# Will this change to a Trainium2 kernel pass its check?

The kernel runs 3 model parts in a row (electra, cnx2, lstm) on the 8 cores of one Trainium2 chip. It is written with Tile and Bass and kept as a source tree under src/, which a build step joins into one file. The check builds it, runs it in the instruction-level simulator with the race detector on, and compares the outputs with a reference. The source before the change passes.

## The change

~~~diff
--- a/src/common/stream.py
+++ b/src/common/stream.py
@@ -25,10 +25,10 @@
                 self.start(s, self.env.nc.gpsimd, load, sem, LOADED * len(group))
     def start(self, s, eng, load, sem, count):
         eng.dma_start(out=load.dst, in_=load.src).then_inc(sem, LOADED)
-        self.here.setdefault(load.name, {})[sem.num] = (sem, count)
+        self.here.setdefault(load.name, []).append((sem, count))
         s.done_at.setdefault((sem, count), []).append(self.env.arena[load.name][:])
     def hold(self, engine, *names, first=None):
         for name in names:
-            for sem, count in [*self.here[name].values()][:first]:
+            for sem, count in self.here[name][:first]:
                 engine.wait_ge(sem, count)
 
--- a/src/electra/ffn.py
+++ b/src/electra/ffn.py
@@ -28,10 +28,11 @@
     tables.warm(env, s, Act.Gelu_apprx_tanh)
     for line, m in evac:
         line.hold(nc.tensor, m)
-    env.stream.hold(nc.tensor, "e_brow", "e_wup")
+    env.stream.hold(nc.tensor, "e_brow")
     done = []
     for g in range(4):
         bank = s.take(BANKS[g])
+        env.stream.hold(nc.tensor, "e_wup", first=g + 1)
         for i in range(GROUP):
             m, ps = GROUP * g + i, bank[:, 128 * i:128 * i + KEEP]
             nc.tensor.matmul(ps, lhsT=a["e_brow"][:, 128 * m:128 * m + 128], rhs=a["ones"][:, 0:KEEP], start=True, stop=False)
@@ -50,8 +51,8 @@
 def down(env, s, hid):
     nc, a, vec, pe, pool = env.nc, env.arena, env.arena["e_vec"], s.pe, s.pool
     parts = []
-    env.stream.hold(nc.tensor, "e_wdown")
     for half in range(2):
+        env.stream.hold(nc.tensor, "e_wdown", first=half + 1)
         ps = s.take((0, half))[0:KEEP, 0:HALF]
         for k in range(16):
             if half == 0 and k % GROUP == 0:
--- a/src/electra/loads.py
+++ b/src/electra/loads.py
@@ -19,7 +19,7 @@
     a, ins = env.arena, env.ins
     up = ins["electra_w_up"].rearrange("(k p) c -> p k c", p=128)
     return [Load("e_wo", a["e_wo"][:], ins["electra_w_o"].rearrange("(h e) d -> e h d", e=64)),
-            *[Load("e_wup", a["e_wup"][:, :, 1024 * h:1024 * h + 1024], up[:, :, 1024 * h:1024 * h + 1024]) for h in range(2)]]
+            *[Load("e_wup", a["e_wup"][:, :, 512 * g:512 * g + 512], up[:, :, 512 * g:512 * g + 512]) for g in range(4)]]
 def residual(env):
     x, res, pid = env.ins["electra_x"], env.arena["e_res"], env.pid["sp"]
     return [Load("e_res", res[0:WIN - HALO, :], x[bass.ds(pid * B_ROWS + 253, WIN - HALO), :]),
@@ -27,5 +27,5 @@
             Load("e_res", res[WIN:KEEP, :], x[bass.ds(pid * A_ROWS, A_ROWS), :])]
 def third(env):
     a, down = env.arena, env.ins["electra_w_down"].rearrange("(k p) c -> p k c", p=128)
-    return [Load("e_wdown", a["e_wdown"][:, 8 * h:8 * h + 8, :], down[:, 8 * h:8 * h + 8, :]) for h in range(2)]
+    return [Load("e_wdown", a["e_wdown"][:, :, 256 * h:256 * h + 256], down[:, :, 256 * h:256 * h + 256]) for h in range(2)]
 
~~~

## Review

The diff replaces a dictionary keyed by semaphore number with a list in Stream.start and lets hold take a prefix of it. The first hunk changes src/common/stream.py: how are semaphores chosen for each group of loads, and in which order are the entries of one name appended?

~~~text
$ cat -n src/common/stream.py | sed -n '1,60p'
1	RING = 12
2	LOADED = 16
3	class Load:
4	    def __init__(self, name, dst, src):
5	        self.name, self.dst, self.src = name, dst, src
6	class Stream:
7	    def __init__(self, env):
8	        self.env, self.at, self.own, self.here = env, 0, 0, {}
9	        self.ring = [env.tc.alloc_semaphore(f"load{i}") for i in range(RING)]
10	    def issue(self, s, loads, queue=None, gate=None):
11	        eng = queue or self.env.nc.sync
12	        if gate and loads:
13	            gate[0].hold(eng, gate[1])
14	        for load in loads:
15	            slot, turn = self.at % RING, self.at // RING
16	            self.at += 1
17	            if turn:
18	                eng.wait_ge(self.ring[slot], LOADED * turn)
19	            self.start(s, eng, load, self.ring[slot], LOADED * (turn + 1))
20	    def issue_pool(self, s, *groups):
21	        for group in groups:
22	            self.own += 1
23	            sem = self.env.tc.alloc_semaphore(f"pload{self.own}")
24	            for load in group:
25	                self.start(s, self.env.nc.gpsimd, load, sem, LOADED * len(group))
26	    def start(self, s, eng, load, sem, count):
27	        eng.dma_start(out=load.dst, in_=load.src).then_inc(sem, LOADED)
28	        self.here.setdefault(load.name, {})[sem.num] = (sem, count)
29	        s.done_at.setdefault((sem, count), []).append(self.env.arena[load.name][:])
30	    def hold(self, engine, *names, first=None):
31	        for name in names:
32	            for sem, count in [*self.here[name].values()][:first]:
33	                engine.wait_ge(sem, count)
~~~

Lines 10-19 give each ring load the next of 12 semaphores and, for a reused slot, a wait for the preceding turn on the issuing engine; lines 20-25 give one group a shared semaphore with the total count. Where are the changed load lists second and third, and the names e_wup and e_wdown, issued, held, placed and read?

~~~text
$ grep -rnE 'e_wup|e_wdown|issue\(|issue_pool|loads\.|\bsecond\(|\bthird\(|done_at|stream\.(here|hold|start)' src
src/electra/rows.py:14:    env.stream.hold(nc.gpsimd, "e_res", "e_vec")
src/electra/rows.py:37:    env.stream.hold(nc.tensor, "e_wo")
src/electra/plan.py:5:    ("e_wup", (128, 4, 2048), BF16), ("e_wdown", (128, 16, D), BF16),
src/electra/ffn.py:31:    env.stream.hold(nc.tensor, "e_brow", "e_wup")
src/electra/ffn.py:39:                mm = nc.tensor.matmul(ps, lhsT=a["e_wup"][:, k, 128 * m:128 * m + 128], rhs=a["e_nT"][:, k, :], start=False, stop=k == 3)
src/electra/ffn.py:46:    s.done(pe, pe.n, "e_wup", "e_brow", "e_nT")
src/electra/ffn.py:53:    env.stream.hold(nc.tensor, "e_wdown")
src/electra/ffn.py:59:            mm = nc.tensor.matmul(ps, lhsT=a["e_hid"][:, k, :], rhs=a["e_wdown"][:, k, HALF * half:HALF * half + HALF], start=k == 0, stop=k == 15)
src/electra/ffn.py:67:    s.done(pe, pe.n, "e_hid", "e_wdown")
src/electra/loads.py:18:def second(env):
src/electra/loads.py:22:            *[Load("e_wup", a["e_wup"][:, :, 1024 * h:1024 * h + 1024], up[:, :, 1024 * h:1024 * h + 1024]) for h in range(2)]]
src/electra/loads.py:28:def third(env):
src/electra/loads.py:30:    return [Load("e_wdown", a["e_wdown"][:, 8 * h:8 * h + 8, :], down[:, 8 * h:8 * h + 8, :]) for h in range(2)]
src/electra/qkv.py:8:    pe, act, dve, hold = s.pe, s.act, s.dve, env.stream.hold
src/cnx2/layer.py:8:        env.stream.issue(s, [loads.pop(0) for _ in range(min(n, len(loads)))], gate=(mail.arrived, mail.arrived.n))
src/cnx2/ffn.py:44:    env.stream.hold(nc.tensor, f"c_wdown{b}")
src/cnx2/prepare.py:20:    env.stream.hold(nc.tensor, f"c_wup{b}")
src/schedule.py:15:    x, small = eloads.first(env)
src/schedule.py:16:    issue(s, x)
src/schedule.py:17:    issue(s, small, queue=env.nc.scalar)
src/schedule.py:21:    env.stream.issue_pool(s, eloads.rows(env), columns.loads(env, "e_stage", eloads.vectors(env)), cloads.small(env, 0), cloads.small(env, 1), lloads.state(env))
src/schedule.py:22:    env.stream.hold(env.nc.sync, "e_wv")
src/schedule.py:23:    issue(s, eloads.second(env) + eloads.third(env))
src/schedule.py:25:    issue(s, eloads.residual(env) + cloads.weights(env, 0) + cloads.weights(env, 1) + lloads.w_back(env)[0:36] + lloads.initial(env))
src/schedule.py:33:    env.stream.issue_pool(s, lloads.w_back(env, "pool")[36:])
src/schedule.py:36:    return lloads.w_in(env) + lloads.mlp_small(env) + lloads.mlp(env)
src/common/lines.py:13:        self.env, self.done_at, self.board, self.credit = env, done, {}, {}
src/common/lines.py:17:        self.done_at.setdefault((line.sem, mark), []).extend(whole)
src/common/lines.py:21:                self.done_at.setdefault((line.sem, line.n), [])
src/common/stream.py:10:    def issue(self, s, loads, queue=None, gate=None):
src/common/stream.py:20:    def issue_pool(self, s, *groups):
src/common/stream.py:29:        s.done_at.setdefault((sem, count), []).append(self.env.arena[load.name][:])
src/common/columns.py:13:    env.stream.hold(nc.tensor, stage)
src/lstm/layer.py:22:    env.stream.issue(s, [loads.pop(0) for _ in range(6)], gate=s.board["y1all1"][0])
src/lstm/layer.py:28:            env.stream.issue(s, [loads.pop(0) for _ in range(min(LOADS[i], len(loads)))], gate=(rec.mails[i % 2].arrived, rec.arrived[i + 1]))
src/lstm/layer.py:51:        env.stream.hold(nc.tensor, "l_bin", "l_win", "l_wback")
src/lstm/prepare.py:6:    env.stream.hold(nc.gpsimd, "l_h0")
src/lstm/prepare.py:18:    env.stream.hold(nc.vector, "l_c0")
src/lstm/prepare.py:26:    env.stream.hold(nc.tensor, "l_wmup")
src/lstm/post.py:29:        self.env.stream.hold(self.nc.gpsimd, "l_bo")
(43 lines in all)
~~~

Line 23 of src/schedule.py issues second and third, and names such as e_vec, l_bin and l_wback are held elsewhere. Hazard named: two more ring loads shift later slots and turns. From schedule.py:15-33: which loads come in which order, on which queues, and what is held between them?

~~~text
$ cat -n src/schedule.py | sed -n '1,60p'
1	from src.cnx2 import layer as cnx2
2	from src.cnx2 import loads as cloads
3	from src.cnx2 import prepare as cprep
4	from src.common import columns, constants, exchange
5	from src.common.lines import section
6	from src.common.map import place
7	from src.electra import attend, ffn, leave, qkv, rows
8	from src.electra import loads as eloads
9	from src.lstm import layer as lstm
10	from src.lstm import loads as lloads
11	from src.lstm import prepare
12	from src.lstm import rows as lrows
13	def electra(env, s):
14	    issue = env.stream.issue
15	    x, small = eloads.first(env)
16	    issue(s, x)
17	    issue(s, small, queue=env.nc.scalar)
18	    constants.build(env, s, 3072)
19	    exchange.hello(env, s)
20	    env.read_core_index("pool")
21	    env.stream.issue_pool(s, eloads.rows(env), columns.loads(env, "e_stage", eloads.vectors(env)), cloads.small(env, 0), cloads.small(env, 1), lloads.state(env))
22	    env.stream.hold(env.nc.sync, "e_wv")
23	    issue(s, eloads.second(env) + eloads.third(env))
24	    env.read_core_index("sp")
25	    issue(s, eloads.residual(env) + cloads.weights(env, 0) + cloads.weights(env, 1) + lloads.w_back(env)[0:36] + lloads.initial(env))
26	    qkv.run(env, s)
27	    attend.run(env, s)
28	    rows.between(env, s)
29	    marks = rows.mix_out(env, s)
30	    hid = ffn.up(env, s, marks)
31	    cprep.cols(env, s, 1, (2, 0))
32	    prepare.initial(env, s, (2, 1))
33	    env.stream.issue_pool(s, lloads.w_back(env, "pool")[36:])
34	    cprep.diagonals(env, s, 0, 3, 7)
35	    leave.turn(env, s, ffn.down(env, s, hid))
36	    return lloads.w_in(env) + lloads.mlp_small(env) + lloads.mlp(env)
37	def run(env):
38	    place(env.arena)
39	    constants.identity(env)
40	    with section(env, "main") as s:
41	        left = electra(env, s)
42	        cnx2.run(env, s, left)
43	        posts = lstm.run(env, s, left)
44	        banks = [b[:] for b in env.arena.banks]
45	        for line in (s.pe, s.act, s.dve):
46	            s.done(line, line.n, *banks)
47	    leave.store(env)
48	    lrows.store(env)
49	    for p in posts:
50	        p.store()
~~~

The grep printed src/electra/loads.py:18-30 as the home of both changed lists. Hazard named: which destination bytes each piece fills, and how many loads stand before it in the ring. How many loads do first, second, residual and third return, in which order?

~~~text
$ cat -n src/electra/loads.py | sed -n '1,40p'
1	from concourse import bass
2	from src.common.stream import Load
3	from src.electra.config import A_ROWS, B_ROWS, HALO, KEEP, WIN
4	def first(env):
5	    a, ins = env.arena, env.ins
6	    x = ins["electra_x"].rearrange("(t p) d -> p t d", p=128)
7	    kp = lambda n: ins[f"electra_w_{n}"].rearrange("(k p) c -> p k c", p=128)
8	    return [Load("e_x", a["e_x"][:, 0:2, :], x[:, 0:2, :]), Load("e_x", a["e_x"][:, 2:5, :], x[:, 2:5, :])], [
9	        Load("e_wqk", a["e_wqk"][:, :, 0:64], kp("q")), Load("e_wqk", a["e_wqk"][:, :, 64:128], kp("k")), Load("e_wv", a["e_wv"][:], kp("v")),
10	        *[Load("e_bqk", a["e_bqk"][64 * i:64 * i + 64, :], ins[f"electra_b_{n}"].unsqueeze(1)) for i, n in enumerate("qk")],
11	        Load("e_bv", a["e_bv"][:], ins["electra_b_v"].unsqueeze(1))]
12	def vectors(env):
13	    return [env.ins[f"electra_{n}"] for n in ("g_a", "b_a", "g_m", "b_m")]
14	def rows(env):
15	    a, ins = env.arena, env.ins
16	    out = [Load("e_vec", a["e_vec"][:, i, :], ins[f"electra_{n}"].partition_broadcast(KEEP)) for i, n in enumerate(("b_o", "g_a", "b_a", "b_down", "g_m", "b_m"))]
17	    return out + [Load("e_brow", a["e_brow"][0:1, :], ins["electra_b_up"].unsqueeze(0))]
18	def second(env):
19	    a, ins = env.arena, env.ins
20	    up = ins["electra_w_up"].rearrange("(k p) c -> p k c", p=128)
21	    return [Load("e_wo", a["e_wo"][:], ins["electra_w_o"].rearrange("(h e) d -> e h d", e=64)),
22	            *[Load("e_wup", a["e_wup"][:, :, 1024 * h:1024 * h + 1024], up[:, :, 1024 * h:1024 * h + 1024]) for h in range(2)]]
23	def residual(env):
24	    x, res, pid = env.ins["electra_x"], env.arena["e_res"], env.pid["sp"]
25	    return [Load("e_res", res[0:WIN - HALO, :], x[bass.ds(pid * B_ROWS + 253, WIN - HALO), :]),
26	            Load("e_res", res[WIN - HALO:WIN, :], x[bass.ds((pid * B_ROWS + 304) % 640, HALO), :]),
27	            Load("e_res", res[WIN:KEEP, :], x[bass.ds(pid * A_ROWS, A_ROWS), :])]
28	def third(env):
29	    a, down = env.arena, env.ins["electra_w_down"].rearrange("(k p) c -> p k c", p=128)
30	    return [Load("e_wdown", a["e_wdown"][:, 8 * h:8 * h + 8, :], down[:, 8 * h:8 * h + 8, :]) for h in range(2)]
~~~

The grep printed src/electra/ffn.py:31, 39, 53 and 59 as holds and readers of e_wup and e_wdown. Hazard named: a matmul in group g or half that reads columns whose load is not yet waited for. Which columns does each iteration read, with which GROUP and HALF?

~~~text
$ cat -n src/electra/ffn.py | sed -n '1,75p'
1	from concourse import mybir
2	from concourse.alu_op_type import AluOpType as Op
3	from src.common import tables
4	from src.common.heat import heat, transpose
5	from src.electra.config import D, KEEP
6	from src.electra.rows import normalize
7	Act = mybir.ActivationFunctionType
8	HALF = D // 2
9	GROUP = 4
10	BANKS = ((3, 0), (3, 1), (1, 0), (1, 1))
11	def up(env, s, marks):
12	    nc, a, ident, col, pe, act, dve = env.nc, env.arena, env.arena["ident"], env.arena["col_a"], s.pe, s.act, s.dve
13	    evac = []
14	    heat(env, s.take((1, 0)), 5)
15	    s.need(nc.scalar, "col_a")
16	    for k in range(4):
17	        bank = (1 + k // 2, k % 2)
18	        ps = s.take(bank)[:, 0:KEEP]
19	        dve.hold(nc.tensor, marks[k])
20	        m = pe(transpose(env, ps, a["e_nx"][:, 128 * k:128 * k + 128], ident[0:KEEP, 0:KEEP]))
21	        if k % 2:
22	            pe.hold(nc.scalar, m)
23	            evac.append((act, act(nc.scalar.activation(a["e_nT"][:, k, :], ps, Act.Identity, bias=col[:, 4 + k:5 + k], scale=col[:, k:k + 1]))))
24	        else:
25	            pe.hold(nc.vector, m)
26	            evac.append((dve, dve(nc.vector.tensor_scalar(out=a["e_nT"][:, k, :], in0=ps, scalar1=col[:, k:k + 1], scalar2=col[:, 4 + k:5 + k], op0=Op.mult, op1=Op.add))))
27	        s.give(bank, *evac[k])
28	    tables.warm(env, s, Act.Gelu_apprx_tanh)
29	    for line, m in evac:
30	        line.hold(nc.tensor, m)
31	    env.stream.hold(nc.tensor, "e_brow", "e_wup")
32	    done = []
33	    for g in range(4):
34	        bank = s.take(BANKS[g])
35	        for i in range(GROUP):
36	            m, ps = GROUP * g + i, bank[:, 128 * i:128 * i + KEEP]
37	            nc.tensor.matmul(ps, lhsT=a["e_brow"][:, 128 * m:128 * m + 128], rhs=a["ones"][:, 0:KEEP], start=True, stop=False)
38	            for k in range(4):
39	                mm = nc.tensor.matmul(ps, lhsT=a["e_wup"][:, k, 128 * m:128 * m + 128], rhs=a["e_nT"][:, k, :], start=False, stop=k == 3)
40	        mark = pe(mm)
41	        pe.hold(nc.scalar, mark)
42	        src = bank.rearrange("p (i c) -> p i c", i=GROUP)[:, :, 0:KEEP]
43	        done.append(act(nc.scalar.activation(a["e_hid"][:, GROUP * g:GROUP * g + GROUP, :], src, Act.Gelu_apprx_tanh)))
44	        s.give(BANKS[g], act, done[g])
45	    tables.warm(env, s, Act.Sqrt)
46	    s.done(pe, pe.n, "e_wup", "e_brow", "e_nT")
47	    s.done(act, act.n, "e_nT")
48	    s.done(dve, dve.n, "e_nT")
49	    return done
50	def down(env, s, hid):
51	    nc, a, vec, pe, pool = env.nc, env.arena, env.arena["e_vec"], s.pe, s.pool
52	    parts = []
53	    env.stream.hold(nc.tensor, "e_wdown")
54	    for half in range(2):
55	        ps = s.take((0, half))[0:KEEP, 0:HALF]
56	        for k in range(16):
57	            if half == 0 and k % GROUP == 0:
58	                s.act.hold(nc.tensor, hid[k // GROUP])
59	            mm = nc.tensor.matmul(ps, lhsT=a["e_hid"][:, k, :], rhs=a["e_wdown"][:, k, HALF * half:HALF * half + HALF], start=k == 0, stop=k == 15)
60	        parts.append((ps, pe(mm)))
61	    s.note("e_weights_free", (pe, pe.n))
62	    marks = normalize(env, s, parts, "e_x1")
63	    s.dve.hold(nc.gpsimd, marks[-1])
64	    m = pool(nc.gpsimd.tensor_tensor(out=a["e_y0"][:], in0=a["e_nx"][:], in1=vec[:, 4, :], op=Op.mult))
65	    pool.hold(nc.gpsimd, m)
66	    s.note("e_y0", (pool, pool(nc.gpsimd.tensor_tensor(out=a["e_y0"][:], in0=a["e_y0"][:], in1=vec[:, 5, :], op=Op.add))))
67	    s.done(pe, pe.n, "e_hid", "e_wdown")
68	    s.done(s.act, s.act.n, "e_hid", "e_mv")
69	    s.done(s.dve, s.dve.n, "e_t", "e_stats", "e_mv", "e_nx")
70	    s.done(pool, pool.n, "e_vec", "e_bias", "e_x1", "e_nx", "e_y0")
71	    return marks
~~~

ffn.py:36-39 with GROUP 4 reads columns 512g to 512g+511 in group g, matching the new e_wup pieces; HALF columns at line 59 match if D is 512. Counting loads.py gives e_x 0-1, small 2-7, e_wo 8, e_wup 9-12, e_wdown 13-14. schedule.py:38 calls place from common.map: where do these tiles lie, and beside whom?

~~~text
$ cat -n src/common/map.py | sed -n '1,60p'
1	from src.cnx2 import plan as cnx2
2	from src.common import constants
3	from src.common.arena import TOTAL
4	from src.electra import plan as electra
5	from src.lstm import plan as lstm
6	def place(a):
7	    small = a.stack(0, constants.PLAN + cnx2.CONSTS + cnx2.SHARED + lstm.CONSTS)
8	    weights = a.stack(small, electra.WEIGHTS)
9	    assert a.stack(small, lstm.MLP + lstm.POST_ROWS) <= weights
10	    kept = a.stack(weights, electra.KEPT + cnx2.MAIL + cnx2.KEPT)
11	    state = a.stack(kept, lstm.STATE)
12	    bridge = a.stack(state, electra.CONSTS + electra.BRIDGE)
13	    work = max(a.stack(bridge, electra.FRONT), a.stack(bridge, electra.BACK), a.stack(state, cnx2.WORK))
14	    cweights = a.stack(work, cnx2.WEIGHTS)
15	    assert a.stack(work, lstm.POST) <= cweights
16	    end = a.stack(cweights, lstm.RECUR + lstm.STORED)
17	    assert end <= TOTAL
~~~

The grep printed src/electra/qkv.py:8, which aliases hold from the stream. Hazard named: a prefix of the list that is no longer the prefix of the dictionary. Which names are held in qkv.py, with which first, before which readers?

~~~text
$ cat -n src/electra/qkv.py | sed -n '1,50p'
1	from concourse import mybir
2	from concourse.alu_op_type import AluOpType as Op
3	from src.common.heat import heat, transpose
4	from src.electra.config import TILES
5	Act = mybir.ActivationFunctionType
6	def run(env, s):
7	    nc, a, ident = env.nc, env.arena, env.arena["ident"]
8	    pe, act, dve, hold = s.pe, s.act, s.dve, env.stream.hold
9	    copied, made = [], []
10	    def turn(t):
11	        hold(nc.tensor, "e_x", first=1 if t < 2 else None)
12	        ps = s.take((t % 2, 0))
13	        for k in range(4):
14	            mm = transpose(env, ps[:, 128 * k:128 * k + 128], a["e_x"][:, t, 128 * k:128 * k + 128], ident[:])
15	        mark = pe(mm)
16	        out, src = a["e_xT"][:, :, 128 * t:128 * t + 128], ps[:, 0:512].rearrange("p (k c) -> p k c", k=4)
17	        if t % 2 == 0:
18	            pe.hold(nc.vector, mark)
19	            copied.append((dve, dve(nc.vector.tensor_copy(out=out, in_=src))))
20	        else:
21	            pe.hold(nc.scalar, mark)
22	            copied.append((act, act(nc.scalar.activation(out, src, Act.Copy))))
23	        s.give((t % 2, 0), *copied[t])
24	    def qkv(t):
25	        copied[t][0].hold(nc.tensor, copied[t][1])
26	        cols = slice(128 * t, 128 * t + 128)
27	        qk, v = a.banks[2][:, t // 4, 128 * (t % 4):128 * (t % 4) + 128], a.banks[3][:, 0, 64 * t:64 * t + 64]
28	        for k in range(4):
29	            nc.tensor.matmul(qk, lhsT=a["e_wqk"][:, k, :], rhs=a["e_xT"][:, k, cols], start=k == 0, stop=k == 3)
30	        for k in range(4):
31	            mm = nc.tensor.matmul(v, lhsT=a["e_xT"][:, k, cols], rhs=a["e_wv"][:, k, :], start=k == 0, stop=k == 3)
32	        made.append(pe(mm))
33	    def keep(cols, i, mark):
34	        width = cols.stop - cols.start
35	        pe.hold(nc.vector, mark)
36	        m = dve(nc.vector.tensor_scalar(out=a["e_qT"][:, cols], in0=a.banks[2][0:64, i, 0:width], scalar1=a["e_bqk32"][0:64, :], scalar2=0.125, op0=Op.add, op1=Op.mult))
37	        dve.hold(nc.scalar, m)
38	        s.give((2, i), act, act(nc.scalar.activation(a["e_kT"][:, cols], a.banks[2][64:128, i, 0:width], Act.Identity, bias=a["e_bqk32"][64:128, :])))
39	        return m
40	    turn(0)
41	    hold(nc.tensor, "e_wqk", "e_wv")
42	    for t in range(TILES):
43	        if t + 1 < TILES:
44	            turn(t + 1)
45	        qkv(t)
46	    hold(nc.vector, "e_bqk", "e_bv")
47	    s.note("e_bv32", (dve, dve(nc.vector.tensor_copy(out=a["e_bv32"][:], in_=a["e_bv"][:]))))
48	    dve.hold(nc.vector, dve(nc.vector.tensor_copy(out=a["e_bqk32"][:], in_=a["e_bqk"][:])))
49	    keep(slice(0, 512), 0, made[3])
50	    m = keep(slice(512, 640), 1, made[4])
~~~

qkv.py:11 takes first=1 of e_x, whose two loads sit on ring slots 0 and 1, so list and dictionary give the same prefix there. map.py:9 lays the lstm MLP tiles over the electra weights. Hazard named: another prefix that now covers fewer semaphores. Which calls pass first, or read done_at, e_weights_free or the ring?

~~~text
$ grep -rnE 'first=|e_weights_free|\.ring|\.here|done_at|hold\(.*l_w|hold = |stream = |issue\(|Load\(' src
src/electra/ffn.py:61:    s.note("e_weights_free", (pe, pe.n))
src/electra/loads.py:8:    return [Load("e_x", a["e_x"][:, 0:2, :], x[:, 0:2, :]), Load("e_x", a["e_x"][:, 2:5, :], x[:, 2:5, :])], [
src/electra/loads.py:9:        Load("e_wqk", a["e_wqk"][:, :, 0:64], kp("q")), Load("e_wqk", a["e_wqk"][:, :, 64:128], kp("k")), Load("e_wv", a["e_wv"][:], kp("v")),
src/electra/loads.py:10:        *[Load("e_bqk", a["e_bqk"][64 * i:64 * i + 64, :], ins[f"electra_b_{n}"].unsqueeze(1)) for i, n in enumerate("qk")],
src/electra/loads.py:11:        Load("e_bv", a["e_bv"][:], ins["electra_b_v"].unsqueeze(1))]
src/electra/loads.py:16:    out = [Load("e_vec", a["e_vec"][:, i, :], ins[f"electra_{n}"].partition_broadcast(KEEP)) for i, n in enumerate(("b_o", "g_a", "b_a", "b_down", "g_m", "b_m"))]
src/electra/loads.py:17:    return out + [Load("e_brow", a["e_brow"][0:1, :], ins["electra_b_up"].unsqueeze(0))]
src/electra/loads.py:21:    return [Load("e_wo", a["e_wo"][:], ins["electra_w_o"].rearrange("(h e) d -> e h d", e=64)),
src/electra/loads.py:22:            *[Load("e_wup", a["e_wup"][:, :, 1024 * h:1024 * h + 1024], up[:, :, 1024 * h:1024 * h + 1024]) for h in range(2)]]
src/electra/loads.py:25:    return [Load("e_res", res[0:WIN - HALO, :], x[bass.ds(pid * B_ROWS + 253, WIN - HALO), :]),
src/electra/loads.py:26:            Load("e_res", res[WIN - HALO:WIN, :], x[bass.ds((pid * B_ROWS + 304) % 640, HALO), :]),
src/electra/loads.py:27:            Load("e_res", res[WIN:KEEP, :], x[bass.ds(pid * A_ROWS, A_ROWS), :])]
src/electra/loads.py:30:    return [Load("e_wdown", a["e_wdown"][:, 8 * h:8 * h + 8, :], down[:, 8 * h:8 * h + 8, :]) for h in range(2)]
src/electra/qkv.py:8:    pe, act, dve, hold = s.pe, s.act, s.dve, env.stream.hold
src/electra/qkv.py:11:        hold(nc.tensor, "e_x", first=1 if t < 2 else None)
src/cnx2/layer.py:8:        env.stream.issue(s, [loads.pop(0) for _ in range(min(n, len(loads)))], gate=(mail.arrived, mail.arrived.n))
src/cnx2/loads.py:9:    return [Load(f"c_wup{b}", a[f"c_wup{b}"][:], ins[f"cnx2_w_up{b}"].rearrange("(k p) c -> p k c", p=128)),
src/cnx2/loads.py:10:            Load(f"c_wdown{b}", a[f"c_wdown{b}"][:], ins[f"cnx2_w_down{b}"].rearrange("(m p) c -> p m c", p=128))]
src/schedule.py:16:    issue(s, x)
src/schedule.py:17:    issue(s, small, queue=env.nc.scalar)
src/schedule.py:23:    issue(s, eloads.second(env) + eloads.third(env))
src/schedule.py:25:    issue(s, eloads.residual(env) + cloads.weights(env, 0) + cloads.weights(env, 1) + lloads.w_back(env)[0:36] + lloads.initial(env))
src/common/lines.py:13:        self.env, self.done_at, self.board, self.credit = env, done, {}, {}
src/common/lines.py:17:        self.done_at.setdefault((line.sem, mark), []).extend(whole)
src/common/lines.py:21:                self.done_at.setdefault((line.sem, line.n), [])
src/common/stream.py:8:        self.env, self.at, self.own, self.here = env, 0, 0, {}
src/common/stream.py:9:        self.ring = [env.tc.alloc_semaphore(f"load{i}") for i in range(RING)]
src/common/stream.py:10:    def issue(self, s, loads, queue=None, gate=None):
src/common/stream.py:18:                eng.wait_ge(self.ring[slot], LOADED * turn)
src/common/stream.py:19:            self.start(s, eng, load, self.ring[slot], LOADED * (turn + 1))
src/common/stream.py:28:        self.here.setdefault(load.name, {})[sem.num] = (sem, count)
src/common/stream.py:29:        s.done_at.setdefault((sem, count), []).append(self.env.arena[load.name][:])
src/common/stream.py:30:    def hold(self, engine, *names, first=None):
src/common/stream.py:32:            for sem, count in [*self.here[name].values()][:first]:
src/common/columns.py:7:        out.append(Load(stage, env.arena[stage][row:row + n, :], v.rearrange("(n c) -> n c", c=128)))
src/common/env.py:11:        self.stream = Stream(self)
src/lstm/layer.py:22:    env.stream.issue(s, [loads.pop(0) for _ in range(6)], gate=s.board["y1all1"][0])
src/lstm/layer.py:28:            env.stream.issue(s, [loads.pop(0) for _ in range(min(LOADS[i], len(loads)))], gate=(rec.mails[i % 2].arrived, rec.arrived[i + 1]))
src/lstm/layer.py:51:        env.stream.hold(nc.tensor, "l_bin", "l_win", "l_wback")
src/lstm/prepare.py:26:    env.stream.hold(nc.tensor, "l_wmup")
(51 lines in all)
~~~

schedule.py:40 opens section from src/common/lines.py, whose lines 13-21 handle the done_at that Stream.start fills under (sem, count). Hazard named: done_at keys or whole-tile release that the finer loads could upset. What does section do with each (sem, count) entry, and does a wait for an earlier count change anything?

~~~text
$ cat -n src/common/lines.py | sed -n '1,75p'
1	from contextlib import contextmanager
2	class Line:
3	    def __init__(self, tc, name, step=1, fresh=False):
4	        self.sem, self.step, self.n, self.name = tc.alloc_semaphore(name, fresh=fresh), step, 0, name
5	    def __call__(self, inst):
6	        inst.then_inc(self.sem, self.step)
7	        self.n += self.step
8	        return self.n
9	    def hold(self, engine, mark):
10	        engine.wait_ge(self.sem, mark)
11	class Section:
12	    def __init__(self, env, done):
13	        self.env, self.done_at, self.board, self.credit = env, done, {}, {}
14	        self.pe, self.act, self.dve, self.pool = env.lines
15	    def done(self, line, mark, *names):
16	        whole = [self.env.arena[n][:] if isinstance(n, str) else self.env.arena.pair_of(n) for n in names]
17	        self.done_at.setdefault((line.sem, mark), []).extend(whole)
18	    def close_lines(self):
19	        for line in (*self.env.lines, *self.env.transfers):
20	            if line.n:
21	                self.done_at.setdefault((line.sem, line.n), [])
22	    def note(self, name, *marks):
23	        self.board[name] = marks
24	    def need(self, engine, *names):
25	        for name in names:
26	            for line, mark in self.board[name]:
27	                line.hold(engine, mark)
28	    def meet(self, *engines):
29	        for engine in engines:
30	            for line in self.env.lines:
31	                line.hold(engine, line.n)
32	    def give(self, bank, line, mark):
33	        self.credit[bank] = (line, mark)
34	    def take(self, bank):
35	        if bank in self.credit:
36	            line, mark = self.credit.pop(bank)
37	            line.hold(self.env.nc.tensor, mark)
38	        return self.env.arena.banks[bank[0]][:, bank[1], :]
39	@contextmanager
40	def section(env, name):
41	    done = {}
42	    with env.tc.tile_critical(name=name, done=done):
43	        sec = Section(env, done)
44	        yield sec
45	        sec.close_lines()
~~~

The grep shows qkv.py:11 as the sole old first= call, and lines.py:15-21 merely lists whole tiles per (sem, count). map.py:8-13 stacks WEIGHTS, KEPT, FRONT and BACK of the electra plan; the first grep printed e_wup and e_wdown at src/electra/plan.py:5. Which bytes do e_wup, e_wdown, e_res and e_x share, and with which widths?

~~~text
$ cat -n src/electra/plan.py | sed -n '1,40p'
1	from src.common.arena import BF16, F32
2	from src.electra.config import D, E, HEADS, KEEP
3	WEIGHTS = [
4	    ("e_wqk", (128, 4, 128), BF16), ("e_wv", (128, 4, 64), BF16), ("e_wo", (64, HEADS, D), BF16),
5	    ("e_wup", (128, 4, 2048), BF16), ("e_wdown", (128, 16, D), BF16),
6	    ("e_brow", (128, 2048), BF16),
7	]
8	CONSTS = [
9	    ("e_bqk", (128, 1), BF16), ("e_bqk32", (128, 1), F32), ("e_bv", (64, 1), BF16), ("e_bv32", (64, 1), F32),
10	    ("e_vec", (KEEP, 6, D), BF16),
11	    ("e_res", (KEEP, D), BF16), ("e_stage", (16, 128), BF16), ("col_a", (128, 16), F32),
12	]
13	BRIDGE = [
14	    ("e_mixT", (64, 648), BF16), ("e_mixR", (64, HEADS, KEEP), BF16), ("e_x1", (KEEP, D), F32), ("e_bias", (KEEP, D), F32), ("e_mv", (KEEP, 8), F32),
15	]
16	FRONT = [
17	    ("e_x", (128, 5, D), BF16), ("e_xT", (128, 4, 640), BF16), ("e_qT", (64, 640), BF16), ("e_kT", (64, 640), BF16),
18	    ("e_v", (128, 5, E), BF16), ("e_p", (128, 2, 640), BF16), ("e_pT", (128, 2, 5, 128), BF16), ("e_max", (128, 8), F32), ("e_sum", (128, 8), F32),
19	]
20	BACK = [
21	    ("e_t", (KEEP, D), F32), ("e_stats", (KEEP, 24), F32), ("e_nx", (KEEP, D), BF16),
22	    ("e_nT", (128, 4, KEEP), BF16), ("e_hid", (128, 16, KEEP), BF16),
23	]
24	KEPT = [("e_y0", (KEEP, D), BF16), ("e_y0all", (KEEP, HEADS, D), BF16)]
~~~

The grep showed src/lstm/layer.py:22 and 28 issuing gated loads and line 51 holding l_wback, a name with many loads. Hazard named: later loads over the electra weights, and ring turns that wait behind a gate. What do these lines wait for, and in which order?

~~~text
$ cat -n src/lstm/layer.py | sed -n '1,60p'
1	from concourse import mybir
2	from src.common import tables
3	from src.common.exchange import Mail
4	from src.common.heat import heat
5	from src.lstm import prepare, rows
6	from src.lstm.config import GROUP, SLOTS, STEPS
7	from src.lstm.post import Post
8	from src.lstm.recur import Recurrence
9	Act = mybir.ActivationFunctionType
10	PLAN = {
11	    4: ["0.project"], 5: ["0.share_x", "0.stats"], 6: ["0.turn"], 7: ["0.up01"], 8: ["0.up2", "1.project"], 9: ["1.share_x", "0.down", "1.stats"],
12	    10: ["0.share_parts", "1.turn", "0.total"], 11: ["0.share_out", "1.up0"],
13	}
14	HEATS = (4, 4, 4, 4, 3, 4, 3, 2, 2, 2, 3)
15	TAIL = ["2.project", "2.share_x", "1.up12", "1.down", "heat 4", "2.stats", "x 1.share_parts", "2.turn", "2.up", "2.down",
16	        "2.share_parts", "1.total", "1.share_out", "heat 5", "2.total", "2.share_out"]
17	SENDS = ("share_x", "share_parts", "share_out")
18	LOADS = (3, 2, 2, 1, 1)
19	def run(env, s, loads):
20	    mails = {n: Mail(env, f"l_{n}") for n in ("x", "p0", "p1", "o0", "o1", "o2")}
21	    posts, rec = [Post(env, s, g, mails["x"], mails[f"p{g % 2}"], mails[f"o{g}"]) for g in range(3)], Recurrence(env, s)
22	    env.stream.issue(s, [loads.pop(0) for _ in range(6)], gate=s.board["y1all1"][0])
23	    tables.warm(env, s, Act.Sigmoid)
24	    rows.gather(env, s)
25	    for i in range(STEPS):
26	        step(env, s, rec, posts, i)
27	        if i < len(LOADS):
28	            env.stream.issue(s, [loads.pop(0) for _ in range(min(LOADS[i], len(loads)))], gate=(rec.mails[i % 2].arrived, rec.arrived[i + 1]))
29	        if i == 8:
30	            rec.mails[0].arrived.hold(env.nc.sync, rec.arrived[9])
31	    assert not loads
32	    rec.close()
33	    rec.mails[(STEPS - 1) % 2].arrived.hold(env.nc.vector, rec.arrived[STEPS])
34	    posts[2].keep(STEPS - 1)
35	    tables.warm(env, s, Act.Sqrt)
36	    for name in TAIL:
37	        if name.startswith("heat"):
38	            heat(env, s.take((3, 1)), int(name[5:]))
39	        elif name.startswith("x "):
40	            s.need(env.nc.gpsimd, "xall2")
41	            stage(posts, name[2:])
42	        else:
43	            stage(posts, name)
44	    return posts
45	def stage(posts, name):
46	    g, what = name.split(".")
47	    getattr(posts[int(g)], what)()
48	def step(env, s, rec, posts, i):
49	    nc, names = env.nc, PLAN.get(i, [])
50	    if i == 0:
51	        env.stream.hold(nc.tensor, "l_bin", "l_win", "l_wback")
52	        s.need(nc.tensor, "part", "l_start")
53	        rec.bias(0)
54	        rec.gates_h(0, stop=False)
55	        s.need(nc.tensor, "y1t_first0")
56	        rec.gates_x(0, (0, 1, 2, 6, 7, 8))
57	        s.need(nc.tensor, "y1t_first1")
58	        rec.ready = s.pe(rec.gates_x(0, (3, 4, 5, 9, 10, 11), stop=True))
59	        s.need(nc.tensor, "y1t")
60	    else:
~~~

ffn.py:8 sets HALF to D // 2 and takes D from src/electra/config.py; the new e_wdown pieces have 256 columns each, and the e_wup pieces 512. Hazard named: a piece narrower or wider than the half that waits for it. What are D, KEEP and the sibling sizes?

~~~text
$ grep -rnE = src/electra/config.py
1:ROWS, D, HEADS, E, FF = 640, 512, 8, 64, 2048
2:CORES = 8
3:A_ROWS, B_ROWS, HALO = 32, 48, 3
4:WIN = B_ROWS + 2 * HALO
5:KEEP = WIN + A_ROWS
6:TILES = ROWS // 128
7:EPS = 1e-5
8:ORDER = (2, 3, 4, 0, 1)
~~~

src/electra/config.py:1 gives D 512, so HALF is 256 and each new e_wdown piece is exactly one half. layer.py:51 holds l_wback whole. Open: src/lstm/loads.py and the race detector's treatment of strided access were not read. Does the check on the changed kernel confirm a pass?

## Verdict

1. The change splits e_wup into four column pieces and e_wdown into two, delays their waits, and keeps every load in a list. Before, ffn.py:31 and 53 waited for all pieces first.
2. Unwaited read, weighing most: ffn.py:36-39 reads columns 512g to 512g+511 in group g; the hold with first=g+1 covers that piece. ffn.py:59 reads HALF = 256 columns (config.py:1), one new piece, across all 16 k. Closed.
3. Prefix: stream.py:14-19 and schedule.py:16-23 put e_x on loads 0-1, small on 2-7, e_wo on 8, e_wup on 9-12, e_wdown on 13-14. Appending keeps that order. qkv.py:11 still gets the first e_x load. Closed.
4. Ring: load 12 reuses slot 0, loads 13 and 14 slots 1 and 2. stream.py:17-18 waits for the preceding turn before each reuse, so count 32 needs the right load. Predecessors are already issued, so no cycle. Closed.
5. Longer lists, as for l_wback at lstm/layer.py:51, wait for earlier counts of the same semaphores; pool groups (stream.py:20-25) repeat one total. No wait is lost.
6. Overwrite: map.py:9 lays lstm tiles over the weights; all pieces are still waited for before the marks at ffn.py:46 and 67. The later overwriting loads were not read in full.
7. Open: the race detector must separate interleaved columns. The old e_wup halves already interleaved, unordered, in a passing kernel; likely exact.

Forecast: passes.

## The check

~~~text
tile_stack_electra_cnx2_lstm.py: 40 modules, 1554 lines
Relative error of output 0 in the simulator: 4.167e-03
Relative error of output 1 in the simulator: 5.171e-03
Relative error of output 2 in the simulator: 6.085e-03
1 passed
~~~

## What the pass rests on

The changed kernel passed with three outputs inside tolerance, which settles the verdict. The candidate is the per-group wait for e_wup in src/electra/ffn.py. The first grep printed holds at src/electra/rows.py:14 and 37; does any wait there, or a transfer on the sync queue, already order the tensor engine after the e_wup loads?

~~~text
$ cat -n src/electra/rows.py | sed -n '1,70p'
1	from concourse import mybir
2	from concourse.alu_op_type import AluOpType as Op
3	from src.cnx2 import prepare
4	from src.common import columns, norm
5	from src.common.constants import edge_masks
6	from src.common.heat import heat
7	from src.electra.config import D, EPS, HEADS, KEEP
8	Act = mybir.ActivationFunctionType
9	HALF = D // 2
10	def between(env, s):
11	    nc, a, vec, x1, pool = env.nc, env.arena, env.arena["e_vec"], env.arena["e_x1"], s.pool
12	    columns.turn(env, s, "e_stage", 16, (0, 1), "col_a")
13	    edge_masks(env, s)
14	    env.stream.hold(nc.gpsimd, "e_res", "e_vec")
15	    s.note("e_x1", (pool, pool(nc.gpsimd.tensor_tensor(out=x1[:], in0=a["e_res"][:], in1=vec[:, 0, :], op=Op.add))))
16	    pool(nc.gpsimd.tensor_tensor(out=a["e_bias"][:], in0=vec[:, 2, :], in1=vec[:, 3, :], op=Op.add))
17	    s.done(pool, pool.n, "e_res", "e_bias")
18	    prepare.cols(env, s, 0, (0, 1))
19	    prepare.diagonals(env, s, 0, 0, 3)
20	def normalize(env, s, parts, residual):
21	    nc, a, t, nx, dve = env.nc, env.arena, env.arena["e_t"], env.arena["e_nx"], s.dve
22	    s.need(nc.vector, residual)
23	    for h in range(2):
24	        cols = slice(HALF * h, HALF * h + HALF)
25	        s.pe.hold(nc.vector, parts[h][1])
26	        m = dve(nc.vector.tensor_tensor(out=t[:, cols], in0=parts[h][0], in1=a["e_x1"][:, cols], op=Op.add))
27	        s.give((0, h), dve, m)
28	        dve.hold(nc.vector, m)
29	        norm.row_chunk_stats(env, s, a["e_stats"], h, t[:, cols])
30	    m = norm.row_scale(env, s, a["e_stats"], 2, a["e_mv"][:], EPS)
31	    dve.hold(nc.vector, m)
32	    return [norm.row_normal(env, s, nx[:, 128 * k:128 * k + 128], t[:, 128 * k:128 * k + 128], a["e_mv"]) for k in range(4)]
33	def mix_out(env, s):
34	    nc, a, vec, x1, pe, pool = env.nc, env.arena, env.arena["e_vec"], env.arena["e_x1"], s.pe, s.pool
35	    parts = []
36	    heat(env, s.take((0, 0)), 8)
37	    env.stream.hold(nc.tensor, "e_wo")
38	    s.need(nc.tensor, "e_mixR")
39	    for half in range(2):
40	        ps = s.take((0, half))[0:KEEP, 0:HALF]
41	        for h in range(HEADS):
42	            mm = nc.tensor.matmul(ps, lhsT=a["e_mixR"][:, h, :], rhs=a["e_wo"][:, h, HALF * half:HALF * half + HALF], start=h == 0, stop=h == HEADS - 1)
43	        parts.append((ps, pe(mm)))
44	    s.done(pe, pe.n, "e_mixR", "e_wo")
45	    marks = normalize(env, s, parts, "e_x1")
46	    s.dve.hold(nc.gpsimd, marks[-1])
47	    m = pool(nc.gpsimd.tensor_tensor(out=x1[:], in0=a["e_nx"][:], in1=vec[:, 1, :], op=Op.mult))
48	    pool.hold(nc.gpsimd, m)
49	    s.note("e_x1", (pool, pool(nc.gpsimd.tensor_tensor(out=x1[:], in0=x1[:], in1=a["e_bias"][:], op=Op.add))))
50	    return marks
~~~

The candidate wait matters where no other chain orders the tensor engine after the e_wup loads. schedule.py:23-25 puts the ring waits on sync ahead of qkv and attend. Which lines in src use nc.sync, and does one of them feed a transfer that ffn.up depends on?

~~~text
$ grep -rnE 'nc\.sync|\bsync\b' src
src/electra/leave.py:38:    nc.sync.dma_start(out=y[256:640, :].rearrange("(r p) d -> p r d", p=B_ROWS), in_=al[HALO:HALO + B_ROWS, :, :])
src/electra/leave.py:39:    nc.sync.dma_start(out=y[0:256, :].rearrange("(r p) d -> p r d", p=A_ROWS), in_=al[WIN:KEEP, :, :])
src/schedule.py:22:    env.stream.hold(env.nc.sync, "e_wv")
src/common/stream.py:11:        eng = queue or self.env.nc.sync
src/common/env.py:15:        self.pid[queue] = {"sp": self.nc.sync, "pool": self.nc.gpsimd}[queue].partition_id()
src/lstm/layer.py:30:            rec.mails[0].arrived.hold(env.nc.sync, rec.arrived[9])
src/lstm/rows.py:35:    env.nc.sync.dma_start(out=env.outs[1].rearrange("(t p) c -> p t c", p=128), in_=env.arena["l_y1r"][:])
src/lstm/post.py:183:        self.nc.sync.dma_start(out=self.env.outs[2][ROWS * g:ROWS * g + ROWS, :], in_=self.a[f"l_out{g}"][:].rearrange("p r f -> p (r f)"))
~~~

The expected failure needs the detector's own rule for ordering. Which files in lib/concourse define RaceCondition or the check of uninitialized or conflicting bytes, and so decide the kind of failure?

~~~text
$ grep -rnE 'RaceCondition|uninitialized|potentially conflicting|race_detect|happens.before' lib/concourse
(library or docs, not printed)
~~~

rows.py:14-15, 22-32, 45 and 50 chain e_res, issued after e_wup on sync, through gpsimd and vector marks to the tensor wait in ffn.py:19. lib/concourse/race_detector.pyi:41-53 and 141 concern race exceptions and descriptor completion. Does the detector count transfers of one queue as completing in order, so that e_res would already cover e_wup?

~~~text
$ cat -n lib/concourse/race_detector.pyi | sed -n '84,160p'
(library or docs, not printed)
~~~

rows.py gives the chain to e_res. The order of transfers within one queue decides whether it covers e_wup; the detector stub alone may not settle it. Which pages in docs/ say whether transfers issued on one queue finish in order or may overtake each other?

~~~text
$ grep -rnE '(same|one) (DMA )?(queue|ring).*(order|FIFO)|in order.*(DMA|queue)|(DMA|queue).*(out of order|in order|FIFO|overtake)' docs
(library or docs, not printed)
~~~

The docs grep pointed to docs/trainium-docs/engines/05-dma-engines.md line 425: for two descriptors in a single queue on the same SDMA engine, the later one's completion guarantees that the earlier one's reads are finished, but not its writes. The e_res chain thus likely does not cover e_wup. Does the detector report a race once group g waits for g pieces instead of g + 1?

The argument first=g + 1 makes the tensor engine wait, before the matmuls of group g, for the load that writes columns 512g to 512g+511 of e_wup. With first=g each group waits for the earlier pieces without its own, and piece 3 is waited for nowhere in ffn.up. The chain through e_res on the same queue likely proves earlier reads, not writes. The race detector should report the e_wup load's write against the first matmuls that read it, even if the bytes have arrived.

~~~diff
--- a/src/electra/ffn.py
+++ b/src/electra/ffn.py
@@ -32,7 +32,7 @@
     done = []
     for g in range(4):
         bank = s.take(BANKS[g])
-        env.stream.hold(nc.tensor, "e_wup", first=g + 1)
+        env.stream.hold(nc.tensor, "e_wup", first=g)
         for i in range(GROUP):
             m, ps = GROUP * g + i, bank[:, 128 * i:128 * i + KEEP]
             nc.tensor.matmul(ps, lhsT=a["e_brow"][:, 128 * m:128 * m + 128], rhs=a["ones"][:, 0:KEEP], start=True, stop=False)
~~~

Data race, likely: the build should succeed, and the run should stop with RaceCondition between a DMA write of e_wup on the sync queue and a tensor engine matmul at ffn.py:40 that reads the same columns.

~~~text
tile_stack_electra_cnx2_lstm.py: 40 modules, 1554 lines
Relative error of output 0 in the simulator: 4.167e-03
Relative error of output 1 in the simulator: 5.171e-03
Relative error of output 2 in the simulator: 6.085e-03
1 passed
~~~

The detector reported no race: the kernel passed with first=g, so something else, likely the e_res chain, already orders those reads and the earlier forecast was wrong. The remaining choice is the turn wait at src/common/stream.py:18, on which each reused ring count rests. Does the run report a semaphore race once that wait is gone?

The turn wait in Stream.issue makes a ring semaphore reach its earlier count before another load may increment it. The change pushes the fourth e_wup piece and both e_wdown pieces onto reused slots 0, 1 and 2, and e_res onto 3, 4 and 5. Slot 5 belongs first to an e_bqk load on the scalar queue and then to an e_res load on sync. Without the wait, increments from both queues can meet the count 16 that vector awaits at qkv.py:46, so the detector should report a semaphore race.

~~~diff
--- a/src/common/stream.py
+++ b/src/common/stream.py
@@ -15,7 +15,7 @@
             slot, turn = self.at % RING, self.at // RING
             self.at += 1
             if turn:
-                eng.wait_ge(self.ring[slot], LOADED * turn)
+                pass
             self.start(s, eng, load, self.ring[slot], LOADED * (turn + 1))
     def issue_pool(self, s, *groups):
         for group in groups:
~~~

Semaphore race, likely: the build should succeed, and the run should stop with SemaphoreRace on a ring semaphore named load0 to load11, likely load5, where increments of two loads are not ordered with a wait.

~~~text
tile_stack_electra_cnx2_lstm.py: 40 modules, 1554 lines
E   concourse.bass_interp.WorkerRaceCondition: Worker process crashed during simulation: 1 (exit code 1), 2 (exit code 1), 3 (exit code 1), 4 (exit code 1), 5 (exit code 1), 6 (exit code 1), 7 (exit code 1), 8 (exit code 1)
E   Worker 1 raised bass_rust.SemaphoreRace: SP (I-306) increments semaphore 105:load0 from 16 to 32 and is not ordered after PE (I-355)'s wait for it >= 16, which can be met by SP (I-233) (incremented it to 16) and also by this update: on hardware the wait may pass after either.
E   (The other workers' errors are in this exception's `raised`, and on stderr.)
1 failed
~~~

## Why

Stream.issue in src/common/stream.py waits for a ring slot's preceding turn before a load reuses its semaphore; load0 serves the first e_x load, then the fourth e_wup piece. Without that wait, the run ended in SemaphoreRace on load0: SP's second increment was not ordered after PE's wait for 16, which either of two SP increments could meet. The holds in src/electra/ffn.py cover the columns each group or half reads, but no run shows them to be needed.

The first try slipped in guessing that the e_res chain did not cover e_wup and so expecting a race: with first=g the kernel passed, and the runs do not isolate what ordered those reads.

In these runs, versions that waited for a ring semaphore's preceding turn before reusing it passed, and the one without that wait failed.

Read before the verdict: src/common/stream.py:1-60, src/schedule.py:1-60, src/electra/loads.py:1-40, src/electra/ffn.py:1-75, src/common/map.py:1-60, src/electra/qkv.py:1-50, src/common/lines.py:1-75, src/electra/plan.py:1-40, src/lstm/layer.py:1-60.
